# Will this change to a Trainium2 kernel pass its check?

The kernel runs 3 model parts in a row (ditxl, bertb, codegen350) on the 8 cores of one Trainium2 chip. It is written with Tile and Bass and kept as a source tree under src/, which a build step joins into one file. The check builds it, runs it in the instruction-level simulator with the race detector on, and compares the outputs with a reference. The source before the change passes.

## The change

~~~diff
--- a/src/codegen350/ff.py
+++ b/src/codegen350/ff.py
@@ -2,27 +2,32 @@
 from src.common.kernel import ACT
 from src.codegen350 import config as c
 HID, SHARE, SUM = 3, (4, 5), 6
-def up(k):
-    t, s, pe, act = k.t, k.s, k.pe, k.act
+def up(k, first, last_chunk):
+    t, s, pe = k.t, k.s, k.pe
     ps = k.bank(HID)[:, : 4 * c.B].rearrange("p (m b) -> p m b", m=4)
-    for m in range(4):
+    if first == 0:
+        pe.wait_ge(s.late_f, 32)
+    for m in range(first, last_chunk):
         for j in range(c.KC):
             last = pe.matmul(ps[:, m, :], t.c_wup[:, j, 128 * m : 128 * m + 128], t.c_hT[:, j, :], start=j == 0, stop=j == c.KC - 1)
-    last.then_inc(s.cf_pe, 1)
-    act.wait_ge(s.cf_pe, 1)
+    if last_chunk == 4:
+        last.then_inc(s.cf_pe, 1)
 def gelu(k):
     t, s = k.t, k.s
     ps = k.bank(HID)[:, : 4 * c.B].rearrange("p (m b) -> p m b", m=4)
+    k.act.wait_ge(s.cf_pe, 1)
     for m in range(4):
         k.act.activation(t.c_hid[:, m, :], ps[:, m, :], ACT.Gelu_apprx_tanh, bias=t.b_cols[:, 62 + m : 63 + m]).then_inc(s.cf_act, 1)
-def share(k):
-    t, s, pe, act, dve = k.t, k.s, k.pe, k.act, k.dve
+def share_start(k):
+    t, s, pe = k.t, k.s, k.pe
     pe.wait_ge(s.cl_dve, 13)
     for a in range(2):
         o, at = k.bank(SHARE[a])[: c.B, :], slice(512 * a, 512 * a + 512)
         pe.matmul(o, t.c_fr[:], t.c_bdn[:, at], start=True, stop=False, skip_group_check=True)
         for i in range(4):
             pe.matmul(o[:, 128 * i : 128 * i + 128], t.c_xm[:, (4 * a + i) % c.XC, :], t.ident[:], start=False, stop=False, skip_group_check=True)
+def share(k):
+    t, s, pe, act, dve = k.t, k.s, k.pe, k.act, k.dve
     for a in range(2):
         o, at = k.bank(SHARE[a])[: c.B, :], slice(512 * a, 512 * a + 512)
         for m in range(4):
--- a/src/codegen350/load.py
+++ b/src/codegen350/load.py
@@ -9,7 +9,7 @@
     return tile[:], src.rearrange("b h (p two) e -> (h p) b (two e)", two=2)
 def keys(k, i):
     issue(k, c.KEYS[i], [piece(k, "k_past", i, (k.t.c_k0, k.t.c_k1, k.t.c_k2, k.t.c_k3)[i])])
-COUNTS = {"late_f": 32, "late_v": 96}
+COUNTS = {"late_v": 96}
 def qkv(k):
     for i, n in enumerate("qkv"):
         k.sp.dma_start(k.t.c_wqkv[:, i], k.ins["codegen350_w_" + n].rearrange("(k p) n -> p k n", p=128)).then_inc(k.s.late_q, 16)
--- a/src/plan.py
+++ b/src/plan.py
@@ -41,10 +41,10 @@
 assert received_end <= EARLY_AT + 2 * 6912 and k0_end <= MIDDLE_AT and weights_end <= k0_at and over_wo_end <= ff_at and k1_end <= ff_at + 10368
 assert c_acts_end <= k2_at and acts_end <= FIRST_AT, (c_acts_end - k2_at, acts_end - FIRST_AT)
 assert FREE >= 0, FREE
-LOADED = {"late_f": {"c_wup", "c_wdn"}, "late_v": {"c_v0", "c_v1", "c_v2", "c_v3", "c_wo"}}
-LATE = LOADED["late_f"] | LOADED["late_v"]
-NEW = {"c_nmax", "c_mrow", "c_ps", "c_dd", "c_u", "c_mix", "c_hid", "c_part", "b_out"}
+LOADED = {"late_v": {"c_v0", "c_v1", "c_v2", "c_v3", "c_wo"}}
+LATE = LOADED["late_v"]
+NEW = {"c_nmax", "c_mrow", "c_ps", "c_dd", "c_u", "c_mix", "c_part", "b_out"}
 SUM = {"c_part", "c_pr", "c_blk", "c_y", "ident"}
 FIRST = {n for n, *_ in PLAN} - LATE - NEW - SUM | {"ident"}
-SECOND = NEW | LATE | {"c_sb", "c_nm", "c_p", "c_xm", "c_z", "c_v", "c_hT", "c_hrow", "c_fr", "c_bdn", "ones", "ident", "b_cols", "b_y"}
+SECOND = NEW | LATE | {"c_sb", "c_nm", "c_p", "c_xm", "c_z", "c_v", "c_hid", "c_wdn", "c_hrow", "c_fr", "c_bdn", "ones", "ident", "b_y"}
 
--- a/src/schedule.py
+++ b/src/schedule.py
@@ -85,21 +85,27 @@
     k.pe.wait_ge(k.s.bd_act, 5)
     k.pe.wait_ge(k.s.ro_act, 1)
     keys.turns(k, 6, (6, 7, 0))
+    k.pe.wait_ge(k.s.ro_act, 2)
+    keys.turns(k, 9, (4,))
+    k.pe.wait_ge(k.s.cr_dve, rot.COLUMNS)
+    keys.turns(k, 10, (5,))
     keys.turned(k, k.pe, 9)
+    keys.turns(k, 11, (6,))
+    keys.turned(k, k.pe, 12)
     down.residual(k, 1)
 def codegen350(k):
     cqkv.ln_start(k)
     down.down(k, 1, 7, 9)
     cqkv.ln_end(k)
-    k.pe.wait_ge(k.s.cl_act, 2)
+    k.pe.wait_ge(k.s.cr_dve, rot.ROT)
     k.pe.wait_ge(k.s.dn_dve, 18)
-    keys.turns(k, 9, (6, 7, 3))
-    k.pe.wait_ge(k.s.cr_dve, rot.ROT)
-    k.pe.wait_ge(k.s.ro_act, 2)
     cqkv.products(k)
-    keys.turned(k, k.pe, 12)
+    k.act.preload_act_table(ACT.Gelu_apprx_tanh)
+    cff.up(k, 0, 2)
+    scores.scores(k)
+    cff.up(k, 2, 4), cff.gelu(k)
+    k.act.preload_act_table_set("natural_log_exp_and_others")
     k.pe.wait_ge(k.s.cq_dve, 4)
-    scores.scores(k)
     for p in range(3):
         down.total(k, 1, p)
     out.rows(k, 1)
@@ -107,11 +113,10 @@
     scores.maximum(k)
     k.pe.wait_ge(k.s.ro_act, 4)
     bout.rows(k)
-    cff.up(k)
     scores.exps(k)
+    cff.share_start(k)
     k.pe.wait_ge(k.s.br_act, 1)
     scores.values(k)
-    cff.gelu(k)
     cff.share(k)
 def program(k):
     tc, nc, s, t = k.tc, k.nc, k.s, k.t
~~~

## Review

The diff rewrites the codegen350 stage order in src/schedule.py and moves key turns, the up projection and the gelu. What does src/schedule.py set as the order around these hunks?

~~~text
$ cat -n src/schedule.py | sed -n '58,135p'
58	    up.late(k, 3, 1)
59	    k.pe.wait_ge(k.s.at_mix, 8)
60	    keys.turns(k, 0, (0, 4, 5))
61	    keys.turned(k, k.pe, 3)
62	    boproj.project(k)
63	    up.late(k, 4, 2)
64	    boproj.ln_start(k)
65	    k.pe.wait_ge(k.s.up_act, 8)
66	    keys.turns(k, 3, (3,))
67	    boproj.ln_end(k)
68	    k.act.preload_act_table(ACT.Gelu_apprx_tanh)
69	    up.gelu(k, 1, 3, 1), up.gelu(k, 1, 4, 2)
70	    keys.turned(k, k.pe, 4)
71	    ff.up(k), ff.residual(k)
72	    k.act.preload_act_table_set("natural_log_exp_and_others")
73	    keys.turns(k, 4, (6, 7))
74	    ff.down(k)
75	    rot.ranks(k), rot.masks(k)
76	    keys.turned(k, k.pe, 6)
77	    ff.ln_start(k)
78	    down.down(k, 1, 0, 2)
79	    ff.ln_end(k)
80	    cqkv.hand_over(k)
81	    k.pool.wait_ge(k.s.x_hand_c, exchange.RECV)
82	    out.rows(k, 0)
83	    down.down(k, 1, 2, 7)
84	    rot.rotation(k, 5)
85	    k.pe.wait_ge(k.s.bd_act, 5)
86	    k.pe.wait_ge(k.s.ro_act, 1)
87	    keys.turns(k, 6, (6, 7, 0))
88	    keys.turned(k, k.pe, 9)
89	    down.residual(k, 1)
90	def codegen350(k):
91	    cqkv.ln_start(k)
92	    down.down(k, 1, 7, 9)
93	    cqkv.ln_end(k)
94	    k.pe.wait_ge(k.s.cl_act, 2)
95	    k.pe.wait_ge(k.s.dn_dve, 18)
96	    keys.turns(k, 9, (6, 7, 3))
97	    k.pe.wait_ge(k.s.cr_dve, rot.ROT)
98	    k.pe.wait_ge(k.s.ro_act, 2)
99	    cqkv.products(k)
100	    keys.turned(k, k.pe, 12)
101	    k.pe.wait_ge(k.s.cq_dve, 4)
102	    scores.scores(k)
103	    for p in range(3):
104	        down.total(k, 1, p)
105	    out.rows(k, 1)
106	def codegen350_end(k):
107	    scores.maximum(k)
108	    k.pe.wait_ge(k.s.ro_act, 4)
109	    bout.rows(k)
110	    cff.up(k)
111	    scores.exps(k)
112	    k.pe.wait_ge(k.s.br_act, 1)
113	    scores.values(k)
114	    cff.gelu(k)
115	    cff.share(k)
116	def program(k):
117	    tc, nc, s, t = k.tc, k.nc, k.s, k.t
118	    k.y0, k.y1 = nc.dram_tensor("y0_rows", [768, 1152], BF), nc.dram_tensor("y1_rows", [384, 768], BF)
119	    def store(*pairs):
120	        for arm in tc.SwitchCoreId([mybir.EngineType.SP], n=128):
121	            if arm.logical % 8 == 0:
122	                for out, src in pairs:
123	                    nc.sync.dma_start(out, src)
124	    used = lambda names: [v[:] for n, v in vars(t).items() if n in names]
125	    first = {(s.enda, 1): used(FIRST) + [k.psum[:]], (s.got0, 1): [k.y0[:, :]]}
126	    for n, tensors in LOADED.items():
127	        first[getattr(s, n), COUNTS[n]] = used(tensors)
128	    with tc.tile_critical(name="layers", done=first):
129	        stream.stream(k)
130	        start(k)
131	        ditxl(k)
132	        bertb(k)
133	        codegen350(k)
134	        k.dve.wait_ge(s.ro_act, 4)
135	        k.dve.wait_ge(s.ck_act, 6)
~~~

Lines 84-105 of src/schedule.py show the old turns 9-11 in banks (6, 7, 3) after cl_act 2 and dn_dve 18; the diff puts them in (4,), (5,), (6,) before down.residual(k, 1). Which banks do down.down, down.residual and down.total, called at lines 89-104, use, and which waits guard them?

~~~text
$ cat -n src/ditxl/down.py | sed -n '1,75p'
1	from src.common import exchange
2	from src.common.kernel import ALU
3	from src.common.stream import RING
4	from src.ditxl import config as c
5	BANKS = ((0, 4, 5), (1, 2, 3))
6	SUM_BANKS = ((6, 7, 6), (1, 2, 3))
7	def down(k, u, first, last_chunk):
8	    t, s, pe, dve = k.t, k.s, k.pe, k.dve
9	    if first == 0:
10	        if u == 0:
11	            for i in (c.WDN, c.WDN + 1):
12	                pe.wait_ge(k.ring[i % RING], 16 * (i // RING + 1))
13	            pe.wait_ge(s.op_act, 12)
14	        else:
15	            dve.wait_ge(s.sent_ff, 3 * exchange.SENT)
16	    for m in range(first, last_chunk):
17	        if m >= 3:
18	            pe.wait_ge(s.dn_dve, 9 * u + m - 2)
19	        ps = k.bank(BANKS[u][m % 3])[:, :384]
20	        for j, n in enumerate(c.CHUNKS):
21	            if m == 0:
22	                pe.wait_ge(s.up_act, 5 * u + j + 1)
23	            mm = pe.matmul(ps, t.d_wdn[:n, j, 128 * m : 128 * m + 128], t.d_hid[:n, j, :], start=j == 0, stop=j == 4)
24	        mm.then_inc(s.dn_pe, 1)
25	        dve.wait_ge(s.dn_pe, 9 * u + m + 1)
26	        dve.tensor_copy(t.d_part[:, :, m, :], ps.rearrange("p (s l) -> p s l", s=8)).then_inc(s.dn_dve, 1)
27	        if m % 3 == 2:
28	            p = m // 3
29	            k.pool.wait_ge(s.dn_dve, 9 * u + m + 1)
30	            f = slice(m - 2, m + 1)
31	            exchange.scatter(k, (t.d_pr0, t.d_pr1)[u][:, :, f, :], t.d_part[:, :, f, :], getattr(s, f"x_ff_{u}{p}"), "R p S m l -> S p R m l", s.sent_ff)
32	def residual(k, u):
33	    t, dve = k.t, k.dve
34	    dve.tensor_tensor(t.d_r[:, u], t.d_r[:, u], t.d_mbd[:].unsqueeze(2).to_broadcast([128, c.KC, c.L]), ALU.add).then_inc(k.s.rd_dve, 1)
35	def total(k, u, p):
36	    t, s, pe, dve = k.t, k.s, k.pe, k.dve
37	    ps = k.bank(SUM_BANKS[u][p])[:, : 3 * c.L]
38	    f = slice(3 * p, 3 * p + 3)
39	    pe.wait_ge(getattr(s, f"x_ff_{u}{p}"), exchange.RECV)
40	    if u == 0:
41	        pe.wait_ge(s.up_act, 5)
42	        if p == 2:
43	            pe.wait_ge(s.rd_dve, 4)
44	    else:
45	        pe.wait_ge(s.dn_dve, 18)
46	    for r in range(8):
47	        mm = pe.matmul(ps, t.ident[:], (t.d_pr0, t.d_pr1)[u][:, r, f, :], start=r == 0, stop=r == 7)
48	    mm.then_inc(s.rd_pe, 1)
49	    dve.wait_ge(s.rd_pe, 3 * u + p + 1)
50	    if p == 0:
51	        dve.wait_ge(s.rd_dve, 10 * u + 1)
52	    for m in range(3):
53	        j = 3 * p + m
54	        dve.scalar_tensor_tensor(t.d_y[:, u, j, :], ps[:, c.L * m : c.L * m + c.L], t.d_mod[:, 3, j : j + 1], t.d_r[:, u, j, :], ALU.mult, ALU.add).then_inc(s.rd_dve, 1)
~~~

Lines 5-6, 37, 39 and 45 of src/ditxl/down.py put total(k, 1, 2) in bank 3 behind x_ff_12 and dn_dve 18. HID in the diff is also 3, so the hazard is that this matmul overwrites bank 3 while gelu reads it. What do the ff.py lines wait for and where does share write?

~~~text
$ cat -n src/codegen350/ff.py | sed -n '1,60p'
1	from src.common import exchange
2	from src.common.kernel import ACT
3	from src.codegen350 import config as c
4	HID, SHARE, SUM = 3, (4, 5), 6
5	def up(k):
6	    t, s, pe, act = k.t, k.s, k.pe, k.act
7	    ps = k.bank(HID)[:, : 4 * c.B].rearrange("p (m b) -> p m b", m=4)
8	    for m in range(4):
9	        for j in range(c.KC):
10	            last = pe.matmul(ps[:, m, :], t.c_wup[:, j, 128 * m : 128 * m + 128], t.c_hT[:, j, :], start=j == 0, stop=j == c.KC - 1)
11	    last.then_inc(s.cf_pe, 1)
12	    act.wait_ge(s.cf_pe, 1)
13	def gelu(k):
14	    t, s = k.t, k.s
15	    ps = k.bank(HID)[:, : 4 * c.B].rearrange("p (m b) -> p m b", m=4)
16	    for m in range(4):
17	        k.act.activation(t.c_hid[:, m, :], ps[:, m, :], ACT.Gelu_apprx_tanh, bias=t.b_cols[:, 62 + m : 63 + m]).then_inc(s.cf_act, 1)
18	def share(k):
19	    t, s, pe, act, dve = k.t, k.s, k.pe, k.act, k.dve
20	    pe.wait_ge(s.cl_dve, 13)
21	    for a in range(2):
22	        o, at = k.bank(SHARE[a])[: c.B, :], slice(512 * a, 512 * a + 512)
23	        pe.matmul(o, t.c_fr[:], t.c_bdn[:, at], start=True, stop=False, skip_group_check=True)
24	        for i in range(4):
25	            pe.matmul(o[:, 128 * i : 128 * i + 128], t.c_xm[:, (4 * a + i) % c.XC, :], t.ident[:], start=False, stop=False, skip_group_check=True)
26	    for a in range(2):
27	        o, at = k.bank(SHARE[a])[: c.B, :], slice(512 * a, 512 * a + 512)
28	        for m in range(4):
29	            if a == 0:
30	                pe.wait_ge(s.cf_act, m + 1)
31	            pe.matmul(o, t.c_hid[:, m, :], t.c_wdn[:, m, at], start=False, stop=False, skip_group_check=True)
32	    pe.wait_ge(s.cs_dve, 10)
33	    for a in range(2):
34	        o, at = k.bank(SHARE[a])[: c.B, :], slice(512 * a, 512 * a + 512)
35	        for h in range(2):
36	            last = pe.matmul(o, t.c_mix[:, h, :], t.c_wo[:, h, at], start=False, stop=h == 1, skip_group_check=True)
37	        last.then_inc(s.cf_pe, 1)
38	    act.wait_ge(s.cf_pe, 2)
39	    act.copy(t.c_part[:, :512], k.bank(SHARE[0])[: c.B, :]).then_inc(s.cf_act, 1)
40	    dve.wait_ge(s.cf_pe, 3)
41	    dve.tensor_copy(t.c_part[:, 512:], k.bank(SHARE[1])[: c.B, :]).then_inc(s.cf_dve, 1)
42	def finish(k):
43	    t, s, pe, dve, pool = k.t, k.s, k.pe, k.dve, k.pool
44	    pool.wait_ge(s.cf_act, 5)
45	    pool.wait_ge(s.cf_dve, 1)
46	    exchange.scatter(k, t.c_pr[:], t.c_part[:], s.x_part, "R t (S f) -> S t R f")
47	    ps = k.bank(SUM)[: c.B, :128]
48	    pe.wait_ge(s.x_part, exchange.RECV)
49	    for r in range(8):
50	        last = pe.matmul(ps, t.ident[: c.B, : c.B], t.c_pr[:, r, :], start=r == 0, stop=r == 7)
51	    last.then_inc(s.cf_pe, 1)
52	    dve.wait_ge(s.cf_pe, 4)
53	    dve.tensor_copy(t.c_blk[:], ps).then_inc(s.cf_dve, 1)
54	    pool.wait_ge(s.cf_dve, 2)
55	    exchange.gather(k, t.c_y[:], t.c_blk[:], s.x_out, "R t f -> S t R f")
~~~

The same lines of src/ditxl/down.py name dn_dve and the x_ff receive as the waits of total, and the diff leaves cq_dve 4 as the wait placed ahead of it. Which lines in all of src/ touch cq_dve, cf_act, cf_pe, late_f and HID, and does any of them order PE behind the gelu before total?

~~~text
$ grep -rnE 'cq_dve|cf_act|cf_pe|late_f|HID|cr_dve' src
src/ditxl/config.py:6:HID = 576
src/schedule.py:97:    k.pe.wait_ge(k.s.cr_dve, rot.ROT)
src/schedule.py:101:    k.pe.wait_ge(k.s.cq_dve, 4)
src/common/sems.py:12:    "rows_c cr_pe cr_dve ck_pe ck_act ck_dve x_hand_c cl_pe cl_dve cl_act cq_pe cq_dve cq_act cs_pe cs_dve cs_act cf_pe cf_act cf_dve x_part x_out"
src/common/sems.py:14:NAMES = ["su_pool", "su_fix", "enda", "got0", "end", "got1", "end2", "late_q", "late_f", "late_v", "sent", "sent_h2", "sent_ff", "sent0", "own0", "sent1", "own1", "at_pe", "at_max", "at_row", "at_exp", "at_pv", "at_mix", *DITXL, *BERTB, *CODEGEN350, *STREAM]
src/plan.py:44:LOADED = {"late_f": {"c_wup", "c_wdn"}, "late_v": {"c_v0", "c_v1", "c_v2", "c_v3", "c_wo"}}
src/plan.py:45:LATE = LOADED["late_f"] | LOADED["late_v"]
src/codegen350/ff.py:4:HID, SHARE, SUM = 3, (4, 5), 6
src/codegen350/ff.py:7:    ps = k.bank(HID)[:, : 4 * c.B].rearrange("p (m b) -> p m b", m=4)
src/codegen350/ff.py:11:    last.then_inc(s.cf_pe, 1)
src/codegen350/ff.py:12:    act.wait_ge(s.cf_pe, 1)
src/codegen350/ff.py:15:    ps = k.bank(HID)[:, : 4 * c.B].rearrange("p (m b) -> p m b", m=4)
src/codegen350/ff.py:17:        k.act.activation(t.c_hid[:, m, :], ps[:, m, :], ACT.Gelu_apprx_tanh, bias=t.b_cols[:, 62 + m : 63 + m]).then_inc(s.cf_act, 1)
src/codegen350/ff.py:30:                pe.wait_ge(s.cf_act, m + 1)
src/codegen350/ff.py:37:        last.then_inc(s.cf_pe, 1)
src/codegen350/ff.py:38:    act.wait_ge(s.cf_pe, 2)
src/codegen350/ff.py:39:    act.copy(t.c_part[:, :512], k.bank(SHARE[0])[: c.B, :]).then_inc(s.cf_act, 1)
src/codegen350/ff.py:40:    dve.wait_ge(s.cf_pe, 3)
src/codegen350/ff.py:44:    pool.wait_ge(s.cf_act, 5)
src/codegen350/ff.py:51:    last.then_inc(s.cf_pe, 1)
src/codegen350/ff.py:52:    dve.wait_ge(s.cf_pe, 4)
src/codegen350/scores.py:10:    pe.wait_ge(s.cq_dve, 3)
src/codegen350/scores.py:23:    pe.wait_ge(s.cq_dve, 4)
src/codegen350/load.py:12:COUNTS = {"late_f": 32, "late_v": 96}
src/codegen350/load.py:19:        k.sp.dma_start(dst[:], k.ins["codegen350_w_" + n].rearrange("(k p) n -> p k n", p=128)).then_inc(k.s.late_f, 16)
src/codegen350/rot.py:7:        dve.memset(t.c_first[:], one).then_inc(s.cr_dve, 1)
src/codegen350/rot.py:8:        dve.memset(t.c_fr[:], one).then_inc(s.cr_dve, 1)
src/codegen350/rot.py:15:        dve.memset(out, value).then_inc(s.cr_dve, 1)
src/codegen350/rot.py:19:    dve.wait_ge(s.cr_dve, 11)
src/codegen350/rot.py:23:            dve.tensor_copy(t.c_row[:, 0, at], t.c_cs[:, 0, :]).then_inc(s.cr_dve, 1)
src/codegen350/rot.py:24:            dve.tensor_scalar(t.c_row[:, 1, at], t.c_cs[:, 1, :], -1.0 if odd else 1.0, None, ALU.mult).then_inc(s.cr_dve, 1)
src/codegen350/rot.py:25:    pe.wait_ge(s.cr_dve, 19)
src/codegen350/rot.py:32:    dve.tensor_copy(t.c_csc[:], ps).then_inc(s.cr_dve, 1)
src/codegen350/rot.py:33:    dve.tensor_copy(t.c_swap[:, :, 0], pairs[:, :, 1]).then_inc(s.cr_dve, 1)
src/codegen350/rot.py:34:    dve.tensor_copy(t.c_swap[:, :, 1], pairs[:, :, 0]).then_inc(s.cr_dve, 1)
src/codegen350/rot.py:35:    dve.wait_ge(s.cr_dve, 22)
src/codegen350/rot.py:36:    dve.tensor_scalar(t.c_swap[:], t.c_swap[:], t.c_csc[:, 1:2], None, ALU.mult).then_inc(s.cr_dve, 1)
src/codegen350/rot.py:37:    dve.wait_ge(s.cr_dve, 23)
src/codegen350/rot.py:39:    dve.scalar_tensor_tensor(t.c_rot[:], t.ident[:], t.c_csc[:, 0:1], swapped, ALU.mult, ALU.add).then_inc(s.cr_dve, 1)
src/codegen350/rot.py:40:    dve.wait_ge(s.cr_dve, 24)
(48 lines in all)
~~~

Lines 30 and 44 of src/codegen350/ff.py are the waits on cf_act in the printed part of the list; both lie after total. Scores waits on cq_dve at lines 10 and 23. Which banks does scores use?

~~~text
$ cat -n src/codegen350/scores.py | sed -n '1,80p'
1	from src.common.kernel import ACT, ALU, AX, BF
2	from src.codegen350 import config as c
3	from src.codegen350.keys import key_t
4	S, TURN, SELF, ROW, SP, DEN, OUT = 0, 4, 5, 6, 7, 1, 2
5	def four(k, bank):
6	    return k.bank(bank)[:, : 4 * c.B].rearrange("p (i b) -> p i b", i=4)
7	def scores(k):
8	    t, s, pe, dve = k.t, k.s, k.pe, k.dve
9	    ps = four(k, S)
10	    pe.wait_ge(s.cq_dve, 3)
11	    for b in range(c.B):
12	        last = pe.matmul(ps[:, :, b], key_t(k, b), t.c_qbd[:, :, b], start=b == 0, stop=False, skip_group_check=True)
13	    last.then_inc(s.cs_pe, 1)
14	    dve.wait_ge(s.cs_pe, 1)
15	    for h in range(2):
16	        at = slice(64 * h, 64 * h + 64)
17	        dve.tensor_copy(t.c_sb[at], ps[at, 2 * h : 2 * h + 2, :]).then_inc(s.cs_dve, 1)
18	def maximum(k):
19	    t, s, pe, dve = k.t, k.s, k.pe, k.dve
20	    tp = k.bank(TURN, dt=BF)[: c.B, :256].rearrange("b (r n) -> b r n", r=2)
21	    own = k.bank(SELF)[: c.B, :2]
22	    pe.wait_ge(s.cs_dve, 2)
23	    pe.wait_ge(s.cq_dve, 4)
24	    pe.wait_ge(s.cq_act, 2)
25	    for r in range(2):
26	        pe.transpose(tp[:, r, :], t.c_sb[:, r, :], t.ident[:])
27	    for h in range(2):
28	        last = pe.matmul(own[:, h : h + 1], t.c_z[:, h, :], t.ones[:64, 0:1], start=True, stop=True)
29	    last.then_inc(s.cs_pe, 1)
30	    dve.wait_ge(s.cs_pe, 2)
31	    dve.reduce_max(t.c_nm[:], tp.rearrange("b r (h n) -> b h r n", h=2), axis=AX.XY, negate=True).then_inc(s.cs_dve, 1)
32	    dve.wait_ge(s.cs_dve, 3)
33	    dve.scalar_tensor_tensor(t.c_nmax[:], own, -1.0, t.c_nm[:], ALU.mult, ALU.min).then_inc(s.cs_dve, 1)
34	    row = k.bank(ROW)[0:1, : 2 * c.B].rearrange("p (h b) -> p h b", h=2)
35	    pe.wait_ge(s.cs_dve, 4)
36	    for h in range(2):
37	        last = pe.matmul(row[:, h, :], t.c_nmax[:, h : h + 1], t.ident[: c.B, : c.B], start=True, stop=True)
38	    last.then_inc(s.cs_pe, 1)
39	    dve.wait_ge(s.cs_pe, 3)
40	    dve.tensor_copy(t.c_mrow[:], row).then_inc(s.cs_dve, 1)
41	def exps(k):
42	    t, s, pe, act = k.t, k.s, k.pe, k.act
43	    ps, sp = four(k, S), k.bank(SP)[:, : 2 * c.B]
44	    flat = lambda v: v.rearrange("p h b -> p (h b)")
45	    pe.wait_ge(s.cs_dve, 5)
46	    for h in range(2):
47	        pe.matmul(ps, t.c_hrow[:, h, :], t.c_mrow[:, h : h + 1, :].to_broadcast([1, 4, c.B]), start=False, stop=h == 1, skip_group_check=True)
48	    pe.matmul(sp, t.ones[:64, :], flat(t.c_z[:]), start=True, stop=False)
49	    pe.matmul(sp, t.ones[0:1, :], flat(t.c_mrow[:]), start=False, stop=True).then_inc(s.cs_pe, 1)
50	    act.wait_ge(s.cs_pe, 4)
51	    for h in range(2):
52	        at = slice(64 * h, 64 * h + 64)
53	        act.activation(t.c_p[at, 2 * h : 2 * h + 2, :], ps[at, 2 * h : 2 * h + 2, :], ACT.Exp, scale=c.SCALE).then_inc(s.cs_act, 1)
54	    act.activation(flat(t.c_ps[:]), sp, ACT.Exp, scale=c.SCALE).then_inc(s.cs_act, 1)
55	def values(k):
56	    t, s, pe, act, dve = k.t, k.s, k.pe, k.act, k.dve
57	    den = k.bank(DEN)[:, : 2 * c.B].rearrange("p (h b) -> p h b", h=2)
58	    out = four(k, OUT)
59	    by_head = lambda v: v.rearrange("p (h r) b -> p h r b", h=2)
60	    pe.wait_ge(s.cs_act, 2)
61	    for r in range(2):
62	        last = pe.matmul(den, t.ones[:], by_head(t.c_p[:])[:, :, r, :], start=r == 0, stop=r == 1)
63	    last.then_inc(s.cs_pe, 1)
64	    for b in range(c.B):
65	        v = (t.c_v0, t.c_v1, t.c_v2, t.c_v3)[b // c.PIECE][:, b % c.PIECE, :]
66	        last = pe.matmul(out[:, :, b], v, t.c_p[:, :, b], start=True, stop=True)
67	    last.then_inc(s.cs_pe, 1)
68	    dve.wait_ge(s.cs_act, 3)
69	    dve.wait_ge(s.cs_pe, 5)
70	    dve.tensor_add(t.c_dd[:], den, t.c_ps[:]).then_inc(s.cs_dve, 1)
71	    act.wait_ge(s.cs_dve, 6)
72	    act.activation(t.c_dd[:], t.c_dd[:], ACT.Ln).then_inc(s.cs_act, 1)
73	    act.wait_ge(s.cs_act, 4)
74	    act.activation(t.c_dd[:], t.c_dd[:], ACT.Exp, scale=-1.0).then_inc(s.cs_act, 1)
75	    dve.wait_ge(s.cq_act, 2)
76	    dve.tensor_mul(t.c_u[:], t.c_ps[:64], t.c_v[:]).then_inc(s.cs_dve, 1)
77	    o = by_head(out)
78	    dve.wait_ge(s.cs_pe, 6)
79	    dve.wait_ge(s.cs_dve, 7)
80	    dve.tensor_add(t.c_u[:], t.c_u[:], o[:64, :, 0, :]).then_inc(s.cs_dve, 1)
~~~

The list of 48 lines was cut, so cq_dve in qkv and the rest of rot were not shown. Which lines of src/codegen350 hold the increments and waits of cq_dve, cq_act, cl_act and cl_dve, and the bank uses?

~~~text
$ grep -rnE 'c[ql]_(dve|act|pe)|ro_act|\.bank\(|BANK|late_[fq]' src/codegen350
src/codegen350/ff.py:7:    ps = k.bank(HID)[:, : 4 * c.B].rearrange("p (m b) -> p m b", m=4)
src/codegen350/ff.py:15:    ps = k.bank(HID)[:, : 4 * c.B].rearrange("p (m b) -> p m b", m=4)
src/codegen350/ff.py:20:    pe.wait_ge(s.cl_dve, 13)
src/codegen350/ff.py:22:        o, at = k.bank(SHARE[a])[: c.B, :], slice(512 * a, 512 * a + 512)
src/codegen350/ff.py:27:        o, at = k.bank(SHARE[a])[: c.B, :], slice(512 * a, 512 * a + 512)
src/codegen350/ff.py:34:        o, at = k.bank(SHARE[a])[: c.B, :], slice(512 * a, 512 * a + 512)
src/codegen350/ff.py:39:    act.copy(t.c_part[:, :512], k.bank(SHARE[0])[: c.B, :]).then_inc(s.cf_act, 1)
src/codegen350/ff.py:41:    dve.tensor_copy(t.c_part[:, 512:], k.bank(SHARE[1])[: c.B, :]).then_inc(s.cf_dve, 1)
src/codegen350/ff.py:47:    ps = k.bank(SUM)[: c.B, :128]
src/codegen350/scores.py:6:    return k.bank(bank)[:, : 4 * c.B].rearrange("p (i b) -> p i b", i=4)
src/codegen350/scores.py:10:    pe.wait_ge(s.cq_dve, 3)
src/codegen350/scores.py:20:    tp = k.bank(TURN, dt=BF)[: c.B, :256].rearrange("b (r n) -> b r n", r=2)
src/codegen350/scores.py:21:    own = k.bank(SELF)[: c.B, :2]
src/codegen350/scores.py:23:    pe.wait_ge(s.cq_dve, 4)
src/codegen350/scores.py:24:    pe.wait_ge(s.cq_act, 2)
src/codegen350/scores.py:34:    row = k.bank(ROW)[0:1, : 2 * c.B].rearrange("p (h b) -> p h b", h=2)
src/codegen350/scores.py:43:    ps, sp = four(k, S), k.bank(SP)[:, : 2 * c.B]
src/codegen350/scores.py:57:    den = k.bank(DEN)[:, : 2 * c.B].rearrange("p (h b) -> p h b", h=2)
src/codegen350/scores.py:75:    dve.wait_ge(s.cq_act, 2)
src/codegen350/load.py:12:COUNTS = {"late_f": 32, "late_v": 96}
src/codegen350/load.py:15:        k.sp.dma_start(k.t.c_wqkv[:, i], k.ins["codegen350_w_" + n].rearrange("(k p) n -> p k n", p=128)).then_inc(k.s.late_q, 16)
src/codegen350/load.py:19:        k.sp.dma_start(dst[:], k.ins["codegen350_w_" + n].rearrange("(k p) n -> p k n", p=128)).then_inc(k.s.late_f, 16)
src/codegen350/rot.py:26:    ps = k.bank(bank)[:, 0:2]
src/codegen350/qkv.py:5:BANKS = {"q": 0, "k": 4, "v": 5, "qr": 1, "kr": 2}
src/codegen350/qkv.py:13:    return Norm(t.c_x[:], t.c_x[:], t.c_c[:], t.c_sq[:], t.c_rstd[:], t.c_t[:], t.eps5[:], c.D, STATS, (s.cl_pe, s.cl_dve, s.cl_act), base, c.SUMS)
src/codegen350/qkv.py:18:        k.dve.tensor_copy(t.c_x[:, :, 48 * i : 48 * i + 48], t.c_ya[:, 6 + i, :, :]).then_inc(s.cl_dve, 1)
src/codegen350/qkv.py:19:    k.pe.wait_ge(s.cl_dve, 2)
src/codegen350/qkv.py:25:    k.dve.tensor_scalar(t.c_xm[:], t.c_x[:], t.c_first[:], None, ALU.mult).then_inc(s.cl_dve, 1)
src/codegen350/qkv.py:29:        ps = k.bank(BANKS[n])[:, : c.B]
src/codegen350/qkv.py:31:            pe.wait_ge(s.late_q, 48)
src/codegen350/qkv.py:34:                pe.wait_ge(s.cl_dve, 5 + j)
src/codegen350/qkv.py:36:        last.then_inc(s.cq_pe, 1)
src/codegen350/qkv.py:37:    act.wait_ge(s.cq_pe, 3)
src/codegen350/qkv.py:39:        act.copy(t.c_v[:, h, :], k.bank(BANKS["v"])[64 * h : 64 * h + 64, : c.B]).then_inc(s.cq_act, 1)
src/codegen350/qkv.py:40:    qr = k.bank(BANKS["qr"])[:, : 4 * c.B].rearrange("p (i b) -> p i b", i=4)
src/codegen350/qkv.py:41:    kr = k.bank(BANKS["kr"])[:, : 2 * c.B].rearrange("p (h b) -> p h b", h=2)
src/codegen350/qkv.py:42:    dve.wait_ge(s.cq_pe, 1)
src/codegen350/qkv.py:43:    dve.tensor_copy(t.c_q[:], k.bank(BANKS["q"])[:, : c.B]).then_inc(s.cq_dve, 1)
src/codegen350/qkv.py:44:    pe.wait_ge(s.cq_dve, 1)
src/codegen350/qkv.py:47:    last.then_inc(s.cq_pe, 1)
(50 lines in all)
~~~

Line 19 of src/codegen350/load.py increments late_f by 16 per tensor. On which queue do these loads of c_wup and c_wdn issue, given that the diff drops late_f from the COUNTS?

~~~text
$ cat -n src/codegen350/load.py | sed -n '1,50p'
1	from src.common.stream import issue
2	from src.codegen350 import config as c
3	def rows(k):
4	    t, sp, g = k.t, k.sp, lambda n: k.ins["codegen350_" + n]
5	    for dst, src in ((t.c_cs[:, 0, :], g("cos")[:, :]), (t.c_cs[:, 1, :], g("sin")[:, :]), (t.c_bdn[:], g("b_down").rearrange("(a d) -> a d", a=1))):
6	        sp.dma_start(dst, src).then_inc(k.s.rows_c, 16)
7	def piece(k, name, i, tile):
8	    src = k.ins["codegen350_" + name][c.PIECE * i : c.PIECE * (i + 1)]
9	    return tile[:], src.rearrange("b h (p two) e -> (h p) b (two e)", two=2)
10	def keys(k, i):
11	    issue(k, c.KEYS[i], [piece(k, "k_past", i, (k.t.c_k0, k.t.c_k1, k.t.c_k2, k.t.c_k3)[i])])
12	COUNTS = {"late_f": 32, "late_v": 96}
13	def qkv(k):
14	    for i, n in enumerate("qkv"):
15	        k.sp.dma_start(k.t.c_wqkv[:, i], k.ins["codegen350_w_" + n].rearrange("(k p) n -> p k n", p=128)).then_inc(k.s.late_q, 16)
16	def ff(k):
17	    for n in ("up", "down"):
18	        dst = k.t.c_wup if n == "up" else k.t.c_wdn
19	        k.sp.dma_start(dst[:], k.ins["codegen350_w_" + n].rearrange("(k p) n -> p k n", p=128)).then_inc(k.s.late_f, 16)
20	def values(k, i):
21	    k.sp.dma_start(*piece(k, "v_past", i, (k.t.c_v0, k.t.c_v1, k.t.c_v2, k.t.c_v3)[i])).then_inc(k.s.late_v, 16)
22	def out(k):
23	    src = k.ins["codegen350_w_o"].rearrange("(h e) n -> e h n", h=2)
24	    for i in range(2):
25	        k.sp.dma_start(k.t.c_wo[64 * i : 64 * i + 64], src).then_inc(k.s.late_v, 16)
~~~

The hunk of src/plan.py removes c_wup, c_hT and b_cols from the names tracked by SECOND and takes c_hid from NEW. Where does the plan place c_hid, c_wup, c_wdn and their neighbours?

~~~text
$ cat -n src/plan.py | sed -n '1,55p'
1	from concourse import mybir
2	from src.common.arena import BASE, END, run
3	from src.bertb import plan as b
4	from src.codegen350 import plan as c
5	from src.ditxl import plan as d
6	BF, F32 = mybir.dt.bfloat16, mybir.dt.float32
7	f, z = "load", "cout"
8	CONST, at = run(
9	    0,
10	    ("ident", [128, 128], BF, f, z), ("ones", [128, 128], BF, f, z), ("ident_f", [128, 128], F32, f, z), ("eps6", [128, 1], F32, f, z), ("eps5", [128, 1], F32, f, z),
11	)
12	D_COLS, at = d.columns(at)
13	B_COLS, at = b.columns(at)
14	C_CONSTS, EARLY_AT = c.consts(at)
15	EARLY, MIDDLE_AT = d.early(EARLY_AT)
16	D_FF, b_ff_at = d.ff(EARLY_AT)
17	B_FF, k0_at = b.ff(b_ff_at)
18	K0, k0_end = c.key(k0_at, 0, "oproj")
19	B_ROUND0, round0_end = b.over_round0(EARLY_AT)
20	C_RECEIVED, received_end = c.received(round0_end)
21	C_WO, _ = c.wo(EARLY_AT)
22	C_WEIGHTS, weights_end = c.weights(b_ff_at)
23	MIDDLE, ROWS_AT = d.middle(MIDDLE_AT)
24	ff_at = MIDDLE_AT + 20736
25	B_OVER_WO, over_wo_end = b.over_wo(MIDDLE_AT)
26	V012, _ = c.values(MIDDLE_AT, 0, 1, 2)
27	V3, _ = c.values(b_ff_at + 18432, 3)
28	C_VALUES = C_RECEIVED + V012 + V3 + C_WO
29	B_OVER_UP, k1_at = b.over_up(ff_at)
30	K1, k1_end = c.key(k1_at, 1, "bup")
31	ROWS, FIRST_AT = d.rows(ROWS_AT)
32	B_ACTS, acts_end = b.acts(ROWS_AT)
33	B_FIRST, k2_at = b.first(FIRST_AT)
34	C_WQKV, _ = c.wqkv(FIRST_AT)
35	C_ACTS, c_acts_end = c.acts(FIRST_AT + 13824)
36	K2, k3_at = c.key(k2_at, 2, "load")
37	K3, end = c.key(k3_at, 3, "load")
38	PLAN = CONST + D_COLS + B_COLS + C_CONSTS + EARLY + D_FF + B_FF + C_VALUES + C_WEIGHTS + MIDDLE + B_ROUND0 + B_OVER_WO + B_OVER_UP
39	PLAN += C_WQKV + ROWS + B_ACTS + B_FIRST + C_ACTS + K0 + K1 + K2 + K3
40	FREE = END - BASE - end
41	assert received_end <= EARLY_AT + 2 * 6912 and k0_end <= MIDDLE_AT and weights_end <= k0_at and over_wo_end <= ff_at and k1_end <= ff_at + 10368
42	assert c_acts_end <= k2_at and acts_end <= FIRST_AT, (c_acts_end - k2_at, acts_end - FIRST_AT)
43	assert FREE >= 0, FREE
44	LOADED = {"late_f": {"c_wup", "c_wdn"}, "late_v": {"c_v0", "c_v1", "c_v2", "c_v3", "c_wo"}}
45	LATE = LOADED["late_f"] | LOADED["late_v"]
46	NEW = {"c_nmax", "c_mrow", "c_ps", "c_dd", "c_u", "c_mix", "c_hid", "c_part", "b_out"}
47	SUM = {"c_part", "c_pr", "c_blk", "c_y", "ident"}
48	FIRST = {n for n, *_ in PLAN} - LATE - NEW - SUM | {"ident"}
49	SECOND = NEW | LATE | {"c_sb", "c_nm", "c_p", "c_xm", "c_z", "c_v", "c_hT", "c_hrow", "c_fr", "c_bdn", "ones", "ident", "b_cols", "b_y"}
~~~

PLAN and NEW show sets and offsets but not the codegen350 placement of c_hid. Lines 4-17 of src/codegen350/scores.py show that PE waits for cq_dve 3 and that, within scores(), DVE reads bank 0. What precedes the fourth cq_dve increment in products, and does it wait for ACT work that follows the gelu?

~~~text
$ cat -n src/codegen350/qkv.py | sed -n '1,65p'
1	from src.common import exchange
2	from src.common.kernel import ALU
3	from src.common.norm_t import Norm, affine, center, mean_pe, scaled, variance
4	from src.codegen350 import config as c
5	BANKS = {"q": 0, "k": 4, "v": 5, "qr": 1, "kr": 2}
6	STATS = (6, 7)
7	def hand_over(k):
8	    k.pool.wait_ge(k.s.bd_dve, 11)
9	    exchange.gather(k, k.t.c_ya[:], k.t.b_y[:], k.s.x_hand_c, "R p k l -> S p R k l")
10	def ln(k):
11	    t, s = k.t, k.s
12	    base = {"pe": 0, "dve": 1, "act": -1}
13	    return Norm(t.c_x[:], t.c_x[:], t.c_c[:], t.c_sq[:], t.c_rstd[:], t.c_t[:], t.eps5[:], c.D, STATS, (s.cl_pe, s.cl_dve, s.cl_act), base, c.SUMS)
14	def ln_start(k):
15	    t, s, m = k.t, k.s, ln(k)
16	    k.dve.wait_ge(s.x_hand_c, exchange.RECV)
17	    for i in range(2):
18	        k.dve.tensor_copy(t.c_x[:, :, 48 * i : 48 * i + 48], t.c_ya[:, 6 + i, :, :]).then_inc(s.cl_dve, 1)
19	    k.pe.wait_ge(s.cl_dve, 2)
20	    mean_pe(k, m, 1), center(k, m, 1)
21	def ln_end(k):
22	    t, s, m = k.t, k.s, ln(k)
23	    variance(k, m, 1), scaled(k, m, 1)
24	    affine(k, m, 1, t.c_hT[:], t.b_cols[:, 46:54], t.b_cols[:, 54:62], [j % c.XC for j in range(c.KC)])
25	    k.dve.tensor_scalar(t.c_xm[:], t.c_x[:], t.c_first[:], None, ALU.mult).then_inc(s.cl_dve, 1)
26	def products(k):
27	    t, s, pe, dve, act = k.t, k.s, k.pe, k.dve, k.act
28	    for i, n in enumerate("qkv"):
29	        ps = k.bank(BANKS[n])[:, : c.B]
30	        if i == 0:
31	            pe.wait_ge(s.late_q, 48)
32	        for j in range(c.KC):
33	            if i == 0:
34	                pe.wait_ge(s.cl_dve, 5 + j)
35	            last = pe.matmul(ps, t.c_wqkv[:, i, j, :], t.c_hT[:, j, :], start=j == 0, stop=j == c.KC - 1)
36	        last.then_inc(s.cq_pe, 1)
37	    act.wait_ge(s.cq_pe, 3)
38	    for h in range(2):
39	        act.copy(t.c_v[:, h, :], k.bank(BANKS["v"])[64 * h : 64 * h + 64, : c.B]).then_inc(s.cq_act, 1)
40	    qr = k.bank(BANKS["qr"])[:, : 4 * c.B].rearrange("p (i b) -> p i b", i=4)
41	    kr = k.bank(BANKS["kr"])[:, : 2 * c.B].rearrange("p (h b) -> p h b", h=2)
42	    dve.wait_ge(s.cq_pe, 1)
43	    dve.tensor_copy(t.c_q[:], k.bank(BANKS["q"])[:, : c.B]).then_inc(s.cq_dve, 1)
44	    pe.wait_ge(s.cq_dve, 1)
45	    for i in range(4):
46	        last = pe.matmul(qr[:, i, :], t.c_rot4[:, i, :], t.c_q[:], start=True, stop=True)
47	    last.then_inc(s.cq_pe, 1)
48	    dve.wait_ge(s.cq_pe, 2)
49	    dve.tensor_copy(t.c_k[:], k.bank(BANKS["k"])[:, : c.B]).then_inc(s.cq_dve, 1)
50	    dve.wait_ge(s.cq_pe, 4)
51	    dve.tensor_copy(t.c_qbd[:], qr).then_inc(s.cq_dve, 1)
52	    pe.wait_ge(s.cq_dve, 2)
53	    for h in range(2):
54	        last = pe.matmul(kr[:, h, :], t.c_rot4[:, 2 * h, :], t.c_k[:], start=True, stop=True)
55	    last.then_inc(s.cq_pe, 1)
56	    dve.wait_ge(s.cq_pe, 5)
57	    dve.wait_ge(s.cq_dve, 3)
58	    own = t.c_qbd[:64].rearrange("p (h r) b -> p h r b", h=2)[:, :, 0, :]
59	    dve.tensor_mul(t.c_z[:], own, kr[:64]).then_inc(s.cq_dve, 1)
~~~

The diff splits the turns into three groups with banks 4, 5 and 6 in src/schedule.py, and scores reads key_t. Which engine empties each turn bank, in what order, and what counts does turned wait for, so that SHARE and BANKS of products in banks 4 and 5 stay ordered?

~~~text
$ cat -n src/codegen350/keys.py | sed -n '1,60p'
1	from src.common.kernel import BF
2	from src.common.stream import RING
3	from src.codegen350 import config as c
4	GROUPS = c.B // c.GROUP
5	def tile(k, b):
6	    t = k.t
7	    return (t.c_k0, t.c_k1, t.c_k2, t.c_k3)[b // c.PIECE], b % c.PIECE
8	def key_t(k, b):
9	    v, i = tile(k, b)
10	    return v[:, i, :]
11	ORDER = (6, 7, 8, 9, 10, 11, 0, 1, 2, 3, 4, 5)
12	def turn(k, r, bank):
13	    s, pe, engine = k.s, k.pe, (k.act, k.dve)[r % 2]
14	    first = c.GROUP * ORDER[r]
15	    v, i = tile(k, first)
16	    if i == 0:
17	        n = c.KEYS[first // c.PIECE]
18	        pe.wait_ge(k.ring[n % RING], 16 * (n // RING + 1))
19	    ps = k.bank(bank, dt=BF)
20	    for b in range(c.GROUP):
21	        last = pe.transpose(ps[:, 128 * b : 128 * b + 128], v[:, i + b, :], k.t.ident[:])
22	    last.then_inc(s.ck_pe, 1)
23	    engine.wait_ge(s.ck_pe, r + 1)
24	    out, src = v[:, i : i + c.GROUP, :], ps.rearrange("p (b n) -> p b n", n=128)
25	    if engine is k.act:
26	        engine.copy(out, src).then_inc(s.ck_act, 1)
27	    else:
28	        engine.tensor_copy(out, src).then_inc(s.ck_dve, 1)
29	def turns(k, first, banks):
30	    for i, bank in enumerate(banks):
31	        turn(k, first + i, bank)
32	def turned(k, engine, n):
33	    engine.wait_ge(k.s.ck_act, (n + 1) // 2)
34	    engine.wait_ge(k.s.ck_dve, n // 2)
~~~

Lines 22 and 35 of src/plan.py place C_WEIGHTS at b_ff_at and C_ACTS at FIRST_AT + 13824 without showing contents. In which of these runs does src/codegen350 place c_hid, c_wup and c_wdn, and which phases bound each?

~~~text
$ cat -n src/codegen350/plan.py | sed -n '1,60p'
1	from concourse import mybir
2	from src.common.arena import run
3	from src.codegen350.config import B, D, E, KC, PIECE, XC
4	BF, F32 = mybir.dt.bfloat16, mybir.dt.float32
5	CACHE = [128, PIECE, 128]
6	def consts(at):
7	    f, z = "load", "cout"
8	    return run(
9	        at,
10	        ("c_rot", [128, 128], BF, f, z), ("c_rot4", [128, 4, 128], BF, f, z), ("c_swap", [128, 64, 2], BF, f, z), ("c_row", [1, 2, 128], F32, f, z), ("c_cs", [1, 2, 16], BF, f, z),
11	        ("c_one", [1, 1], F32, f, z), ("c_csc", [128, 2], F32, f, z), ("c_hrow", [1, 2, 128], BF, f, z),
12	        ("c_first", [128, 1], F32, f, z), ("c_fr", [1, B], BF, f, z), ("c_bdn", [1, D], BF, f, z),
13	    )
14	def key(at, i, first):
15	    return run(at, (f"c_k{i}", CACHE, BF, first, "cattn"))
16	def received(at):
17	    return run(at, ("c_ya", [128, 8, XC, 48], BF, "boproj", "cqkv"))
18	def values(at, *pieces):
19	    return run(at, *((f"c_v{i}", CACHE, BF, "bout", "cattn") for i in pieces))
20	def wo(at):
21	    return run(at, ("c_wo", [128, 2, D], BF, "bout", "cout"))
22	def wqkv(at):
23	    return run(at, ("c_wqkv", [128, 3, KC, 128], BF, "bup", "cqkv"))
24	def weights(at):
25	    return run(at, ("c_wup", [128, KC, 512], BF, "bdn", "cattn"), ("c_wdn", [128, 4, D], BF, "bdn", "cout"))
26	def acts(at):
27	    f, x, h = "bdn", [128, XC, B], [128, B]
28	    return run(
29	        at,
30	        ("c_x", x, BF, "bout", "cout"), ("c_c", x, BF, "cqkv", "cqkv"), ("c_sq", x, BF, "cqkv", "cqkv"), ("c_rstd", h, F32, "cqkv", "cqkv"),
31	        ("c_t", x, BF, "cqkv", "cqkv"), ("c_hT", [128, KC, B], BF, "cqkv", "cattn"),
32	        ("c_q", h, BF, "cqkv", "cattn"), ("c_k", h, BF, "cqkv", "cattn"), ("c_v", [64, 2, B], BF, "cqkv", "cattn"), ("c_qbd", [128, 4, B], BF, "cqkv", "cattn"),
33	        ("c_z", [64, 2, B], BF, "cqkv", "cattn"), ("c_sb", [128, 2, B], BF, "cattn", "cattn"), ("c_nm", [B, 2], F32, "cattn", "cattn"),
34	        ("c_nmax", [B, 2], BF, "cattn", "cattn"), ("c_mrow", [1, 2, B], BF, "cattn", "cattn"), ("c_p", [128, 4, B], BF, f, "cattn"),
35	        ("c_ps", [128, 2, B], F32, "cattn", "cattn"), ("c_dd", [128, 2, B], F32, "cattn", "cattn"), ("c_u", [64, 2, B], F32, "cattn", "cattn"), ("c_mix", [128, 2, B], BF, "cattn", "cout"),
36	        ("c_hid", [128, 4, B], BF, "cattn", "cout"), ("c_xm", x, BF, "cqkv", "cout"), ("c_part", [B, D], BF, "cout", "cout"),
37	        ("c_pr", [B, 8, 128], BF, "cqkv", "cout"), ("c_blk", [B, 128], BF, "cout", "cout"), ("c_y", [B, 8, 128], BF, "cqkv", "cout"),
38	    )
~~~

Line 39 of src/ditxl/down.py makes PE wait on x_ff_12 before the bank 3 sum. What are RECV and the definitions in exchange, and does any of them name a wait on ACT?

~~~text
$ grep -rnE 'RECV|SENT|def |wait_ge|inc' src/common/exchange.py
2:RECV = 16
3:SENT = 16
5:def gather(k, every, mine, sem, pattern, sent=None):
7:def scatter(k, every, mine, sem, pattern, sent=None):
9:def to_rank0(k, dst_of, src, sem, sent, own):
13:            k.pool.dma_start(dst_of(0), src).then_inc(own, 16)
23:def wait_rank0(engine, sems, sends, sent, own):
26:            engine.wait_ge(sent, sends * TO0)
28:        engine.wait_ge(own, 16 * sends)
30:            engine.wait_ge(sem, 7 * TO0)
~~~

Lines 42-59 of src/codegen350/qkv.py show that cq_dve 4 follows DVE work on PE products; those lines name no wait for ACT. The grep of exchange.py gave RECV = 16 and no ACT wait in scatter. No order from gelu to PE before total was found. Open: the old bytes under c_hid and c_wup, the stream issue of late_f, bank 4 and 5 users before turns 9 and 10, and the ACT tables. Does the check report the bank 3 race?

## Verdict

1. The change runs cff.up and gelu before down.total(k, 1, p); previously up followed all totals. HID is 3 (ff.py:4), and SUM_BANKS[1][2] is also 3 (down.py:6).
2. Gelu reads bank 3 on ACT (ff.py:15-17). Total p = 2 then writes bank 3 on PE (down.py:37, 46-47). Both start at column 0, so they overlap.
3. In the new order PE waits before that write for cq_dve 4, x_ff_12 and dn_dve 18. cq_dve 4 comes from DVE after PE products (qkv.py:42-59). dn_dve comes from DVE copies (down.py:25-26), and x_ff_12 from a Pool scatter behind dn_dve (down.py:29-31). None follows gelu. The PE wait on cf_act stands in share (ff.py:30), after the totals.
4. Bank 3 before up: dn_dve 18 precedes it, so the last down copy is done.
5. Turn 11 in bank 6 follows turned 9, which covers turn 6; turned 12 precedes the statistics in banks 6 and 7 and products in banks 4 and 5 (keys.py:32-34, qkv.py:5-6). Earlier users of banks 4 and 5 before turns 9 and 10 stay open.
6. late_f reaches 32 by two loads of 16 (ff loads, load.py:16-19), and up waits for 32. The stream issue order, the bytes under c_hid and the ACT table loads stay open, with lower weight.
7. Step 3 weighs most: the PE overwrite and ACT read of bank 3 are unordered, so the race detector likely reports them.

Forecast: data race.

## The check

~~~text
tile_stack_ditxl_bertb_codegen350.py: 43 modules, 1822 lines
E   concourse.bass_interp.WorkerRaceCondition: Worker process crashed during simulation: 3 (exit code 1), 4 (exit code 1), 5 (exit code 1)
E   Worker 3 raised bass_rust.PsumBankConflict: PSUM bank conflict (core 2): PE WRITE(banks) and the earlier Activation READ(banks) both use PSUM bank 3, partitions 0-31, and nothing orders them: the earlier instruction is Activation instruction #105 and engine PE is only synchronized with Activation instructions through #99. Two engines may not access one 2048-byte PSUM bank within the same 32-partition quadrant at the same time, reads included and whether or not their bytes overlap (here partitions 0-127 on Activation and 0-127 on PE): the bank is one single-ported RAM per partition and the hardware does not arbitrate. On trn2 the NEFF runs to completion and NRT reports TRAINIUM_NC_ERROR_TYPE_PSUM_COLLISION (NRT_EXEC_COMPLETED_WITH_ERR, code 1004), a colliding read can return corrupted data and a colliding Activation or DVE write is mostly dropped; measured for every pairing of a PE write, an Activation read or write and a DVE read or write in one block, clean across quadrants and across banks. Order the two with a semaphore wait, or put them on different banks. (neuron-cc's schedu
E   Prior Instruction I-4714 : ACT Activation out=[dt.bfloat16@timed_kernel/c_hid_242_set+288:[[384, 128], [1, 96]]] in=[dt.float32@banks_set+1824:[[4096, 128], [1, 96]], dt.float32@timed_kernel/b_cols_124_set+65:[[74, 128], [1, 1]], 1, 0] func=ActivationFunctionType.Gelu_apprx_tanh  update:S[cf_act]++1 layer=timed_kernel
E   Current Instruction I-4748 :  PE Matmult wait:S[dn_dve]>=18 out=[dt.float32@banks_set+1536:[[4096, 128], [1, 144]]] in=[dt.bfloat16@timed_kernel/d_pr1_158_set+288:[[3456, 128], [1, 144]], dt.bfloat16@timed_kernel/ident_94_set:[[128, 128], [1, 128]]] start_tensor_calc=True stop_tensor_calc=False tile_size=(128, 128) tile_position=(0, 0)  layer=timed_kernel
E   Prior READ AP: PhysicalAccessPattern(ap=[[4096, 128], [1, 96]], offset=1824, dtype=dt.float32, dynamic_ap_info=None, memref='banks', memsetref='banks_set', shape_register=None, bass_ap=None)
E   Current WRITE AP: PhysicalAccessPattern(ap=[[4096, 128], [1, 144]], offset=1536, dtype=dt.float32, dynamic_ap_info=None, memref='banks', memsetref='banks_set', shape_register=None, bass_ap=None)
E   Prior Instruction Traceback:
E     File "test_sim_stack_ditxl_bertb_codegen350.py", line 1161, in test_tile_stack_ditxl_bertb_codegen350
E       _rtest()
E     File "test_sim_stack_ditxl_bertb_codegen350.py", line 867, in test_tile_stack_ditxl_bertb_codegen350
E       _ret = tile_stack_ditxl_bertb_codegen350_kernel(tc, ins, outs)
E     File "src/main.py:27, in tile_stack_ditxl_bertb_codegen350_kernel
E       schedule__program(k)
E     File "src/schedule.py:138, in schedule__program
E       schedule__codegen350(k)
E     File "src/schedule.py:106, in schedule__codegen350
E       codegen350_ff__up(k, 2, 4), codegen350_ff__gelu(k)
E     File "src/codegen350/ff.py:20, in codegen350_ff__gelu
E       k.act.activation(t.c_hid[:, m, :], ps[:, m, :], common_kernel__ACT.Gelu_apprx_tanh, bias=t.b_cols[:, 62 + m : 63 + m]).then_inc(s.cf_act, 1)
E   Current Instruction Traceback:
E     File "test_sim_stack_ditxl_bertb_codegen350.py", line 1161, in test_tile_stack_ditxl_bertb_codegen350
E       _rtest()
E     File "test_sim_stack_ditxl_bertb_codegen350.py", line 867, in test_tile_stack_ditxl_bertb_codegen350
E       _ret = tile_stack_ditxl_bertb_codegen350_kernel(tc, ins, outs)
E     File "src/main.py:27, in tile_stack_ditxl_bertb_codegen350_kernel
E       schedule__program(k)
E     File "src/schedule.py:138, in schedule__program
E       schedule__codegen350(k)
E     File "src/schedule.py:110, in schedule__codegen350
E       ditxl_down__total(k, 1, p)
E     File "src/ditxl/down.py:47, in ditxl_down__total
E       mm = pe.matmul(ps, t.ident[:], (t.d_pr0, t.d_pr1)[u][:, r, f, :], start=r == 0, stop=r == 7)
E   (The other workers' errors are in this exception's `raised`, and on stderr.)
1 failed
~~~

## Finding the cause

Worker 3 reports a PSUM bank 3 conflict between the gelu read on ACT and the total matmul on PE. A wait of PE on cf_act before the third total would order the two. cf_act is raised once per gelu chunk, four times in line 20 of src/codegen350/ff.py. Does the kernel pass with that wait?

The message names an ACT gelu read of bank 3 (I-4714, src/codegen350/ff.py:20) and a later PE matmul into bank 3 (I-4748, src/ditxl/down.py:47), with PE synchronized with ACT through instruction 99 while the read is 105. HID is 3 in ff.py and SUM_BANKS[1][2] is 3 in down.py. The diff put cff.up(k, 2, 4) and cff.gelu(k) at src/schedule.py:106, ahead of the totals at line 110. Before the third total PE waits for cq_dve 4, x_ff_12 and dn_dve 18, none raised by gelu, so the matmul can start while ACT still reads. Formerly up and gelu came after the totals. The gelu raises cf_act four times; PE waits for it in share, after the overwrite.

~~~diff
--- a/src/schedule.py
+++ b/src/schedule.py
@@ -107,6 +107,8 @@
     k.act.preload_act_table_set("natural_log_exp_and_others")
     k.pe.wait_ge(k.s.cq_dve, 4)
     for p in range(3):
+        if p == 2:
+            k.pe.wait_ge(k.s.cf_act, 4)
         down.total(k, 1, p)
     out.rows(k, 1)
 def codegen350_end(k):
~~~

The bank 3 conflict should go away, because PE writes the third sum after all four gelu reads, while up and gelu keep their early place. No wait of gelu on a total is visible, so no deadlock is expected. The check likely passes; the placement of c_hid and the load order of late_f were not fully read.

~~~text
tile_stack_ditxl_bertb_codegen350.py: 43 modules, 1824 lines
Relative error of output 0 in the simulator: 2.491e-03
Relative error of output 1 in the simulator: 5.698e-03
Relative error of output 2 in the simulator: 7.306e-03
1 passed
~~~

## Why

The diff issues cff.up and cff.gelu in src/schedule.py before the down.total loop. HID in src/codegen350/ff.py and the third entry of SUM_BANKS[1] in src/ditxl/down.py are both bank 3. PE's waits for cq_dve 4, x_ff_12 and dn_dve 18 do not follow gelu, and its wait on cf_act stands later, in share. The failing run reported a PsumBankConflict between gelu's fourth ACT read and total's PE matmul in bank 3. With one PE wait for cf_act 4 added before the third total, and nothing else changed, the check passed.

In these runs the check held with the third total issued before up and gelu, or with PE waiting for all four gelu reads before that total, and failed with up and gelu issued first and no such wait.

Read before the verdict: src/schedule.py:58-135, src/ditxl/down.py:1-75, src/codegen350/ff.py:1-60, src/codegen350/scores.py:1-80, src/codegen350/load.py:1-50, src/plan.py:1-55, src/codegen350/qkv.py:1-65, src/codegen350/keys.py:1-60, src/codegen350/plan.py:1-60.
